# Will this change to a Trainium2 kernel pass its check?

The kernel runs 3 model parts in a row (bertb, ebf, cerebras) on the 8 cores of one Trainium2 chip. It is written with Tile and Bass and kept as a source tree under src/, which a build step joins into one file. The check builds it, runs it in the instruction-level simulator with the race detector on, and compares the outputs with a reference. The source before the change passes.

## The change

~~~diff
--- a/src/bertb/attend.py
+++ b/src/bertb/attend.py
@@ -19,7 +19,7 @@
         nc.tensor.wait_ge(att["mx"], j - 1)
     for b in range(2):
         key = 640 * half + 320 * b
-        op = nc.tensor.matmul(banks[:, b, 0:320], k.t[f"q{head}"][0:64, q : q + m], k.t[f"k{head}"][0:64, key : key + 320], start=True, stop=True)
+        op = nc.tensor.matmul(banks[:, b, 0:320], k.t[f"q{head}"][:, q : q + m], k.t[f"k{head}"][:, key : key + 320], start=True, stop=True)
     op.then_inc(att["sc"], 1)
     nc.vector.wait_ge(att["sc"], j + 1)
     nc.vector.tensor_reduce(k.t["pm"][0:m, j % 8 : j % 8 + 1], banks[:, :, 0:320], AX.XY, ALU.max).then_inc(att["mx"], 1)
@@ -109,7 +109,8 @@
     nc, s = k.nc, k.s
     nc.tensor.wait_ge(s.act, n.act)
     nc.tensor.wait_ge(s.dve, n.dve)
-    nc.tensor.wait_ge(s.pool, n.pool)
+    nc.tensor.wait_ge(s.pool, 12)
+    nc.scalar.preload_act_table_set("natural_log_exp_and_others")
     nc.scalar.wait_ge(s.pe, n.pe)
     nc.vector.wait_ge(s.pe, n.pe)
     nc.vector.memset(k.t["mixa"][:, T:], 0.0)
@@ -140,6 +141,7 @@
 def windows_of_a(k, n):
     nc, s, t = k.nc, k.s, k.t
     nc.gpsimd.wait_ge(s.att["mv"], 3)
+    nc.gpsimd.wait_ge(s.pool, n.pool)
     send = t["send"][0:64]
     nc.gpsimd.tensor_copy(send[:, :, 0:64], t["mixa"][:, 0:SEG0].rearrange("p (r q) -> p r q", r=8)).then_inc(s.pool, 1)
     segs = windows(t["mixa"], SEG0 - 4, 40).rearrange("p (g r) q -> p g r q", g=3)
--- a/src/bertb/ffn.py
+++ b/src/bertb/ffn.py
@@ -12,6 +12,7 @@
     nc, s, t = k.nc, k.s, k.t
     wo = [k.u[f"bertb_wo{h}"] for h in range(2)]
     nc.tensor.wait_ge(s.first["own"], 64)
+    nc.tensor.wait_ge(s.first["rows0"], 32)
     nc.tensor.wait_ge(s.att["mx"], 2 * 16)
     for i in ORDER:
         m = TILES[i][1]
--- a/src/bertb/load.py
+++ b/src/bertb/load.py
@@ -1,23 +1,23 @@
 from concourse import bass
 from src.bertb.config import D, SEG0, SEGS, WIN
 from src.bertb.plan import B_DOWN, B_O
-from src.common import vec
-def rows_act(k):
+def first_act(k):
     nc, s, rows = k.nc, k.s, k.t["rows0"]
+    for i, name in enumerate(("bertb_w_q", "bertb_w_k", "bertb_w_v")):
+        nc.scalar.dma_start(out=k.t["wraw"][:, i], in_=k.ins[name][:, :].rearrange("(k p) n -> p k n", p=128)).then_inc(s.first["wqkv"], 16)
     for i, name in enumerate(("bertb_b_q", "bertb_b_k", "bertb_b_v")):
         nc.scalar.dma_start(out=rows[0:1, 192 * i : 192 * i + 192], in_=bass.AP(k.ins[name], 0, [[192, 1], [1, 192]])).then_inc(s.first["row"], 16)
-    for col, name in ((B_O, "bertb_b_o"), (B_DOWN, "bertb_b_down")):
-        nc.scalar.dma_start(out=rows[0:1, col : col + D], in_=bass.AP(k.ins[name], 0, [[D, 1], [1, D]])).then_inc(s.first["row"], 16)
-    vec.load(nc, s, k.ins, k.t["vec_rows"])
-    for i, name in enumerate(("bertb_g_m", "bertb_b_m")):
-        nc.scalar.dma_start(out=k.t["gm_bm"][:, i, :], in_=bass.AP(k.ins[name], 0, [[0, 120], [1, D]])).then_inc(s.first["bcast"], 16)
 def first_sync(k):
-    nc, s, x = k.nc, k.s, k.ins["bertb_x"]
-    for i, name in enumerate(("bertb_w_q", "bertb_w_k", "bertb_w_v")):
-        nc.sync.dma_start(out=k.t["wraw"][:, i], in_=k.ins[name][:, :].rearrange("(k p) n -> p k n", p=128)).then_inc(s.first["wqkv"], 16)
-    tiles = x[:, :].rearrange("(t p) d -> p t d", p=128)
+    nc, s = k.nc, k.s
+    tiles = k.ins["bertb_x"][:, :].rearrange("(t p) d -> p t d", p=128)
     for i in range(5):
         nc.sync.dma_start(out=k.t["xs"][:, 2 * i : 2 * i + 2, :], in_=tiles[:, 2 * i : 2 * i + 2, :]).then_inc(s.first[f"x{i}"], 16)
+def rows_sync(k):
+    nc, s = k.nc, k.s
+    for col, name in ((B_O, "bertb_b_o"), (B_DOWN, "bertb_b_down")):
+        nc.sync.dma_start(out=k.t["rows0"][0:1, col : col + D], in_=bass.AP(k.ins[name], 0, [[D, 1], [1, D]])).then_inc(s.first["rows0"], 16)
+    for i, name in enumerate(("bertb_g_m", "bertb_b_m")):
+        nc.sync.dma_start(out=k.t["gm_bm"][:, i, :], in_=bass.AP(k.ins[name], 0, [[0, 120], [1, D]])).then_inc(s.first["bcast"], 16)
 def own_sync(k, pid):
     nc, s, x, own, pad = k.nc, k.s, k.ins["bertb_x"], k.t["own"], k.dram["xpad"]
     last = SEG0 + 256 * (SEGS - 1) - 4
--- a/src/bertb/output.py
+++ b/src/bertb/output.py
@@ -8,7 +8,4 @@
         for g in range(3):
             row = 512 + 256 * g + 32 * rank
             to_rank0(out[row : row + 32, :], y0[40 * g + 4 : 40 * g + 36, 1, :], "out0")
-        if rank == 0:
-            k.nc.gpsimd.wait_ge(k.s.rx["out0"], SENDS * sum(exchange.engines(r) for r in range(8)))
-        k.nc.gpsimd.wait_ge(k.s.tx, exchange.ARRIVED + SENDS * exchange.engines(rank))
 
--- a/src/bertb/plan.py
+++ b/src/bertb/plan.py
@@ -10,11 +10,11 @@
         ("xT", [128, 6, PAD], BF16, 15360),
         ("wraw", [128, 3, 6, 192], BF16, 30816),
         ("wab", [128, 3, 6, 128], BF16, 37728),
-        ("ka", [65, T], BF16, 42336),
-        ("kb", [65, T], BF16, 44896),
-        ("qa", [65, T], BF16, 47456),
+        ("ka", [128, T], BF16, 42336),
+        ("kb", [128, T], BF16, 44896),
+        ("qa", [128, T], BF16, 47456),
         ("qbn", [64, PAD], BF16, 50016),
-        ("qb", [65, 8 * HALF], BF16, 52608),
+        ("qb", [128, 8 * HALF], BF16, 52608),
         ("vab", [128, 10, 2, 128], BF16, 54080),
         ("recv", [128, 8, LOC], BF16, 59200),
         ("rows0", [1, 2496], BF16, 62144),
--- a/src/bertb/project.py
+++ b/src/bertb/project.py
@@ -3,27 +3,35 @@
 from src.bertb.plan import AB, RAW
 from src.common.types import ACT, ALU
 CHUNKS = ((0, 512), (512, 512), (1024, 256))
-SELECT = 16
+SELECT = 12
+def frames(k, n):
+    nc, s, t = k.nc, k.s, k.t
+    nc.gpsimd.wait_ge(s.pool, n.pool)
+    for name in ("qa", "ka", "kb", "qb"):
+        nc.gpsimd.memset(t[name][64:128, :], 0.0).then_inc(s.pool, 1)
+    nc.gpsimd.wait_ge(s.pool, n.pool + 4)
+    for head in range(2):
+        nc.gpsimd.memset(t["vab"][:, :, head, HEAD:], 1.0).then_inc(s.pool, 1)
+    nc.gpsimd.wait_ge(s.pool, n.pool + 6)
+    for name in ("ka", "kb"):
+        nc.gpsimd.memset(t[name][64:65, :], 1.0).then_inc(s.pool, 1)
+    return n._replace(pool=n.pool + 8)
 def select(k, n):
     nc, s, t = k.nc, k.s, k.t
     h, not_h = 0, 1
-    nc.vector.memset(t["ka"][64:65, :], 1.0).then_inc(s.dve, 1)
-    nc.vector.memset(t["kb"][64:65, :], 1.0).then_inc(s.dve, 1)
-    for head in range(2):
-        nc.vector.memset(t["vab"][:, :, head, HEAD:], 1.0).then_inc(s.dve, 1)
     raw = t["rows0"][0:1, RAW:AB].rearrange("p (i c) -> p i c", i=3)
     ab = t["rows0"][0:1, AB : AB + 384].rearrange("p (i c) -> p i c", i=3)
     par = t["par"]
     pairs = [(t["wab"][:, i], t["wraw"][:, i], 128) for i in range(3)] + [(ab, raw, 1)]
     nc.vector.wait_ge(s.dve, n.dve)
     nc.vector.wait_ge(s.first["wqkv"], 48)
-    nc.vector.wait_ge(s.first["row"], 80)
+    nc.vector.wait_ge(s.first["row"], 48)
     for out, src, p in pairs:
         nc.vector.tensor_scalar(out[:, :, 0:64], src[:, :, 0:64], par[0:p, not_h : not_h + 1], None, ALU.mult).then_inc(s.dve, 1)
     for out, src, p in pairs:
         nc.vector.tensor_copy(out[:, :, 64:128], src[:, :, 64:128]).then_inc(s.dve, 1)
     for i, (out, src, p) in enumerate(pairs):
-        nc.vector.wait_ge(s.dve, n.dve + 5 + i)
+        nc.vector.wait_ge(s.dve, n.dve + 1 + i)
         nc.vector.scalar_tensor_tensor(out[:, :, 0:64], src[:, :, 128:192], par[0:p, h : h + 1], out[:, :, 0:64], ALU.mult, ALU.add).then_inc(s.dve, 1)
     return n._replace(dve=n.dve + SELECT)
 def transposes(k, n, lo, hi):
@@ -47,7 +55,7 @@
 def groups_before(i):
     return i + 3 * (i // 4)
 def evacs(i):
-    return i // 2 + 1 + 3 * (i // 4)
+    return i // 2 + 1 + 3 * (i // 4) + (SELECT if i % 2 == 0 and i >= 4 else 0)
 def chunk(k, n, c):
     nc, s, t = k.nc, k.s, k.t
     lo, size = CHUNKS[c]
@@ -57,14 +65,14 @@
         g = 3 * c + j
         bank = 4 + g % 4
         pe = n.pe + done + g + 1
-        before = n._replace(act=n.act + done // 2 + g, dve=n.dve + done // 2 + g)
+        before = n._replace(act=n.act + done // 2 + g, dve=n.dve + SELECT + done // 2 + g)
         if j == 0:
             nc.tensor.wait_ge(s.act, before.act)
             nc.tensor.wait_ge(s.dve, before.dve)
         elif g >= 4:
             was = n.act + min(4 * ((g - 4) // 3) + 4, 10) // 2 + g - 3
             nc.tensor.wait_ge(s.act, was)
-            nc.tensor.wait_ge(s.dve, was - n.act + n.dve)
+            nc.tensor.wait_ge(s.dve, was - n.act + n.dve + SELECT)
         if j < 2:
             w = 1 - j
             ps = k.arena.bank(bank, 128, size)
@@ -94,11 +102,12 @@
             nc.scalar.copy(out[64:128], v[64:128]).then_inc(s.act, 1)
 def emit(k, n):
     k.nc.tensor.wait_ge(k.s.pool, 4)
-    k.nc.tensor.wait_ge(k.s.dve, n.dve)
     for c in range(3):
         transposes(k, n, 4 * c, min(4 * c + 4, 10))
+        if c == 0:
+            select(k, n._replace(dve=n.dve + 2))
         chunk(k, n, c)
-    return n._replace(pe=n.pe + 19, act=n.act + 14, dve=n.dve + 14)
+    return n._replace(pe=n.pe + 19, act=n.act + 14, dve=n.dve + 14 + SELECT)
 def half_of_b(k, n):
     nc, s, par = k.nc, k.s, k.t["par"]
     nc.vector.memset(k.t["qbn"][:, T:], 0.0).then_inc(s.dve, 1)
--- a/src/cerebras/output.py
+++ b/src/cerebras/output.py
@@ -1,13 +1,10 @@
 from src.cerebras.config import COLS
 from src.common import exchange
 SENDS = 2
-def send(k, n, sent):
+def send(k, n):
     k.nc.gpsimd.wait_ge(k.s.dve, n.dve)
     k.nc.gpsimd.wait_ge(k.s.act, n.act)
     for rank, to_rank0 in exchange.arms(k):
         for i in range(2):
             to_rank0(k.dram["y2"][128 * i : 128 * i + 128, COLS * rank : COLS * rank + COLS], k.t["y2"][:, i, :], "out2")
-        if rank == 0:
-            k.nc.gpsimd.wait_ge(k.s.rx["out2"], SENDS * sum(exchange.engines(r) for r in range(8)))
-        k.nc.gpsimd.wait_ge(k.s.tx, sent(rank) + SENDS * exchange.engines(rank))
 
--- a/src/cerebras/plan.py
+++ b/src/cerebras/plan.py
@@ -24,7 +24,7 @@
             ("qb_raw", [128, T], BF16, 12448),
             ("qb2", [128, 128], BF16, 12960),
             ("vc", [128, 2, T], BF16, 13216),
-            ("mask", [128, 3, T], BF16, 74048),
+            ("mask", [128, 3, T], BF16, 28320),
             ("prob2", [128, 3, T], BF16, 14240),
             ("prob2T", [128, 3, 2, 128], BF16, 15776),
             ("mix_own", [128, 384], BF16, 17312),
--- a/src/common/consts.py
+++ b/src/common/consts.py
@@ -17,8 +17,9 @@
             ("stat", [128, 32], F32, 3968),
         ],
     )
+def load_id(nc, s, t):
+    nc.sync.dma_start(out=t["pid"][:], in_=bass.AP(nc.partition_id_tensor, 0, [[0, 128], [1, 1]])).then_inc(s.first["pid"], 16)
 def emit(nc, s, n, t):
-    nc.sync.dma_start(out=t["pid"][:], in_=bass.AP(nc.partition_id_tensor, 0, [[0, 128], [1, 1]])).then_inc(s.first["pid"], 16)
     nc.vector.memset(t["vec_rows"][:], 0.0).then_inc(s.dve, 1)
     nc.vector.memset(t["ones"][:], 1.0).then_inc(s.dve, 1)
     nc.vector.memset(t["par"][:, 4:5], -0.5).then_inc(s.dve, 1)
--- a/src/common/exchange.py
+++ b/src/common/exchange.py
@@ -13,9 +13,17 @@
         mask = groups.get_dma_mask_from_physical(arm.pa.phys, phys)
         def send(out, in_, sem):
             k.nc.gpsimd.remote_dma(
-                out_ap=out, in_ap=in_, remote_sem=k.s.rx[sem], local_sem=k.s.tx, pid=to.pnc, routing_id=to.rid, dma_engine_mask=mask
+                out_ap=out, in_ap=in_, remote_sem=k.s.rx[sem], local_sem=k.s.sent, pid=to.pnc, routing_id=to.rid, dma_engine_mask=mask
             )
         yield rank, send
+def finish(k, broadcasts, sends):
+    for arm in k.nc.gpsimd.switch_core_id(n=128):
+        rank = arm.logical % N_CORE
+        if rank == 0:
+            for sem, count in sends:
+                k.nc.gpsimd.wait_ge(k.s.rx[sem], count * sum(engines(r) for r in range(N_CORE)))
+        k.nc.gpsimd.wait_ge(k.s.sent, engines(rank) * sum(count for _, count in sends))
+    k.nc.gpsimd.wait_ge(k.s.tx, ARRIVED * broadcasts)
 def engines(rank):
     return 16 if rank < 4 else 8
 
--- a/src/common/sems.py
+++ b/src/common/sems.py
@@ -10,9 +10,10 @@
     att: dict
     rx: dict
     tx: object
+    sent: object
 ATT = ("sc", "mx", "nm", "rw", "rc", "st", "ex", "av", "mv")
 RX = ("mix0", "key0", "key1", "val0", "val1", "hand", "mix2", "row2", "stat2", "sum2", "out0", "out1", "out2", "seg2")
-FIRST = ("pid", "wqkv", "x0", "x1", "x2", "x3", "x4", "vec", "row", "xpad", "own", "bcast", "pbpad", "row1", "row2", "vec2", "xs2", "ebf_bias0", "ebf_bias1")
+FIRST = ("pid", "wqkv", "x0", "x1", "x2", "x3", "x4", "vec", "row", "rows0", "xpad", "own", "bcast", "pbpad", "row1", "row2", "vec2", "xs2", "ebf_bias0", "ebf_bias1")
 def alloc(tc):
     new = tc.alloc_semaphore
     return Sems(
@@ -25,5 +26,6 @@
         att={k: new(f"att_{k}") for k in ATT},
         rx={k: new(f"rx_{k}") for k in RX},
         tx=new("tx"),
+        sent=new("sent"),
     )
 
--- a/src/common/vec.py
+++ b/src/common/vec.py
@@ -16,11 +16,11 @@
         c += n
     raise KeyError(name)
 def load(nc, s, ins, rows):
-    nc.scalar.wait_ge(s.dve, 1)
+    nc.sync.wait_ge(s.dve, 1)
     for name, n in COLUMNS:
         if name and name not in BY_CORE:
             c = column(name)
-            nc.scalar.dma_start(out=rows[c % 128 : c % 128 + n, c // 128, :], in_=bass.AP(ins[name], 0, [[128, n], [1, 128]])).then_inc(
+            nc.sync.dma_start(out=rows[c % 128 : c % 128 + n, c // 128, :], in_=bass.AP(ins[name], 0, [[128, n], [1, 128]])).then_inc(
                 s.first["vec"], 16
             )
 def transpose(nc, s, n, arena, rows, ident, vec, bank):
--- a/src/ebf/gate.py
+++ b/src/ebf/gate.py
@@ -4,13 +4,13 @@
 from src.common.vec import column
 from src.ebf.config import CH, EPS, LOC
 ORDER = tuple(range(12, 24)) + tuple(range(12))
-SUM_AT, SQ_AT = 18, 24
+SUM_AT = 18
 def up(k, n):
     nc, s, t = k.nc, k.s, k.t
     bias = cols(t["vec"], column("ebf_b_in"), 24)
     for i, h in enumerate(ORDER):
         if i == SUM_AT:
-            sum_channels(k, n, t["uT"], 4, n.act + 12)
+            sum_channels(k, n)
             center(k, n)
         w = k.u[f"ebf_in{h // 6}"]
         if h % 6 == 0:
@@ -25,15 +25,12 @@
         nc.scalar.wait_ge(s.pe, n.pe + i + 1 + (i >= SUM_AT))
         dst = t["uT"][:, h - 12, :] if h >= 12 else t["aT"][:, h, :]
         nc.scalar.activation(out=dst, in_=ps, func=ACT.Gelu_apprx_tanh, bias=bias[h]).then_inc(s.act, 1)
-    nc.tensor.wait_ge(s.dve, n.dve + 3)
-    sum_channels(k, n, t["sq"], 5, 0)
     scale(k, n)
-    return n._replace(pe=n.pe + 26, act=n.act + 24, dve=n.dve + 19, pool=n.pool + 1)
-def sum_channels(k, n, x, bank, act):
-    if act:
-        k.nc.tensor.wait_ge(k.s.act, act)
+    return n._replace(pe=n.pe + 27, act=n.act + 24, dve=n.dve + 20, pool=n.pool + 1)
+def sum_channels(k, n):
+    k.nc.tensor.wait_ge(k.s.act, n.act + 12)
     ones = k.t["ones"][:, 0:128]
-    accumulate(k.nc, k.arena.bank(bank, 128, LOC), [(ones, x[:, c, :]) for c in range(12)]).then_inc(k.s.pe, 1)
+    accumulate(k.nc, k.arena.bank(4, 128, LOC), [(ones, k.t["uT"][:, c, :]) for c in range(12)]).then_inc(k.s.pe, 1)
 def everywhere(stat):
     return stat.unsqueeze(1).broadcast_to([128, 12, LOC])
 def center(k, n):
@@ -46,17 +43,25 @@
     nc.vector.tensor_tensor(t["sq"][:], t["cT"][:], t["cT"][:], ALU.mult).then_inc(s.dve, 1)
 def scale(k, n):
     nc, s, t = k.nc, k.s, k.t
+    nc.tensor.wait_ge(s.dve, n.dve + 3)
+    var = k.arena.bank(5, LOC, 1)
+    accumulate(nc, var, [(t["sq"][:, c, :], t["ones"][:, 0:1]) for c in range(12)]).then_inc(s.pe, 1)
     nc.vector.wait_ge(s.pe, n.pe + 26)
-    nc.vector.tensor_scalar(t["mean_g"][:], k.arena.bank(5, 128, LOC), 1.0 / CH, EPS, ALU.mult, ALU.add).then_inc(s.dve, 1)
+    nc.vector.tensor_scalar(t["var_g"][:, 0:1], var, 1.0 / CH, EPS, ALU.mult, ALU.add).then_inc(s.dve, 1)
     nc.gpsimd.wait_ge(s.dve, n.dve + 4)
-    nc.gpsimd.tensor_tensor(t["rstd_g"][:], t["mean_g"][:], t["par"][:, 4:5].broadcast_to([128, LOC]), ALU.pow).then_inc(s.pool, 1)
+    nc.gpsimd.tensor_tensor(t["var_g"][:, 1:2], t["var_g"][:, 0:1], t["par"][0:LOC, 4:5], ALU.pow).then_inc(s.pool, 1)
     nc.vector.wait_ge(s.pool, n.pool + 1)
-    nc.vector.tensor_tensor(t["cT"][:], t["cT"][:], everywhere(t["rstd_g"][:]), ALU.mult).then_inc(s.dve, 1)
+    nc.vector.tensor_scalar(t["diag_g"][:], t["ident"][0:LOC, 0:LOC], t["var_g"][:, 1:2], None, ALU.mult).then_inc(s.dve, 1)
+    nc.tensor.wait_ge(s.dve, n.dve + 5)
+    rstd = k.arena.bank(4, 128, LOC)
+    accumulate(nc, rstd, [(t["ones_f"][0:LOC, :], t["diag_g"][:])]).then_inc(s.pe, 1)
+    nc.vector.wait_ge(s.pe, n.pe + 27)
+    nc.vector.tensor_tensor(t["cT"][:], t["cT"][:], everywhere(rstd), ALU.mult).then_inc(s.dve, 1)
     gain, bias = cols(t["vec"], column("ebf_g_s"), 12), cols(t["vec"], column("ebf_b_s"), 12)
-    nc.vector.wait_ge(s.dve, n.dve + 5)
+    nc.vector.wait_ge(s.dve, n.dve + 6)
     for c in range(12):
         nc.vector.tensor_scalar(t["uT"][:, c, :], t["cT"][:, c, :], gain[c], bias[c], ALU.mult, ALU.add).then_inc(s.dve, 1)
-    nc.vector.wait_ge(s.dve, n.dve + 17)
+    nc.vector.wait_ge(s.dve, n.dve + 18)
     for side, edge in ((2, slice(0, 4)), (3, slice(LOC - 4, LOC))):
         nc.vector.tensor_scalar(t["uT"][:, :, edge], t["uT"][:, :, edge], t["par"][:, side : side + 1], None, ALU.mult).then_inc(s.dve, 1)
 
--- a/src/ebf/hand.py
+++ b/src/ebf/hand.py
@@ -17,6 +17,7 @@
         op = nc.tensor.transpose(k.arena.bank16(0, 128, m, m * c), t["xhat3"][:, 128 * c : 128 * c + 128], t["ident"][0:m, 0:m])
     op.then_inc(s.pe, 1)
     nc.vector.wait_ge(s.pe, n.pe + 1)
+    nc.vector.wait_ge(s.tx, 80)
     nc.vector.tensor_copy(t["hand_own"][:].rearrange("p c q -> p (c q)"), k.arena.bank16(0, 128, 6 * m)).then_inc(s.dve, 1)
     nc.gpsimd.wait_ge(s.dve, n.dve + 4)
     exchange.gather(k, t["hand_all"][:].rearrange("p r c q -> p r (c q)"), t["hand_own"][:].rearrange("p c q -> p (c q)"), "hand", "R p f -> S p R f")
--- a/src/ebf/output.py
+++ b/src/ebf/output.py
@@ -1,13 +1,10 @@
 from src.common import exchange
 SENDS = 3
-def send(k, n, sent):
+def send(k, n):
     k.nc.gpsimd.wait_ge(k.s.dve, n.dve)
     k.nc.gpsimd.wait_ge(k.s.act, n.act)
     for rank, to_rank0 in exchange.arms(k):
         for g in range(3):
             row = 256 * g + 32 * rank
             to_rank0(k.dram["y1"][row : row + 32, :], k.t["y1"][32 * g : 32 * g + 32, :], "out1")
-        if rank == 0:
-            k.nc.gpsimd.wait_ge(k.s.rx["out1"], SENDS * sum(exchange.engines(r) for r in range(8)))
-        k.nc.gpsimd.wait_ge(k.s.tx, sent(rank) + SENDS * exchange.engines(rank))
 
--- a/src/ebf/plan.py
+++ b/src/ebf/plan.py
@@ -9,7 +9,7 @@
 PE_VALUES = PE_KEYS + 6
 PE_QUERIES = PE_VALUES + 2
 PE_GATE = PE_QUERIES + 6
-PE_CONV = PE_GATE + 26
+PE_CONV = PE_GATE + 27
 PE_GATE_OUT = PE_CONV + 3
 PE_ATTEND = PE_GATE_OUT + 6
 PE_PROJECT = PE_ATTEND + 2
@@ -34,10 +34,12 @@
             ("cT", [128, 12, LOC], BF16, 15392),
             ("sq", [128, 12, LOC], BF16, 18272),
             ("mean_g", [128, LOC], F32, 21152),
-            ("rstd_g", [128, LOC], F32, 21632),
+            ("var_g", [LOC, 2], F32, 21632),
+            ("diag_g", [LOC, LOC], F32, 27840),
             ("gated", [128, 12, MID], BF16, 22112),
             ("pairT", [128, 12, MID], BF16, 24576),
-            ("mT", [128, 12, OWN], BF16, 27040),
+            ("mT", [128, 12, OWN], BF16, 15392),
+            ("ones_f", [128, 128], F32, 27328),
             ("prob", [128, 2, D], BF16, 29344),
             ("probT", [128, 2, 6, 128], BF16, 32416),
             ("key_all", [128, 8, 6, OWN], BF16, 35648),
@@ -48,15 +50,15 @@
             ("key_own", [128, 6, OWN], BF16, 58496),
             ("value_own", [OWN, D], BF16, 59648),
             ("qT", [128, 6, LOC], BF16, 61184),
-            ("x2", [OWN, D], BF16, 62624),
-            ("xhat2", [OWN, D], BF16, 64160),
-            ("h2T", [128, 6, OWN], BF16, 65696),
-            ("hid1T", [128, 12, OWN], BF16, 66848),
-            ("y1", [OWN, D], BF16, 69152),
-            ("hand_all", [128, 8, 6, 32], BF16, 70688),
-            ("max_sum", [LOC, 24], F32, 73760),
-            ("sel", [LOC, OWN], BF16, 73856),
-            ("ha_own", [128, 6, OWN], BF16, 66848),
+            ("x2", [OWN, D], BF16, 62720),
+            ("xhat2", [OWN, D], BF16, 64256),
+            ("h2T", [128, 6, OWN], BF16, 65792),
+            ("hid1T", [128, 12, OWN], BF16, 66944),
+            ("y1", [OWN, D], BF16, 61184),
+            ("hand_all", [128, 8, 6, 32], BF16, 69248),
+            ("max_sum", [LOC, 24], F32, 27232),
+            ("sel", [LOC, OWN], BF16, 27040),
+            ("ha_own", [128, 6, OWN], BF16, 66944),
             ("xhat3", [32, D], BF16, 54080),
             ("hand_own", [128, 6, 32], BF16, 58496),
         ],
--- a/src/ebf/project.py
+++ b/src/ebf/project.py
@@ -43,6 +43,7 @@
     return n._replace(pe=n.pe + 2, dve=n.dve + 2, act=n.act + 1)
 def send(k, n):
     nc, s, t = k.nc, k.s, k.t
+    nc.gpsimd.wait_ge(s.tx, 16)
     for i in range(2):
         nc.gpsimd.wait_ge(s.dve, n.dve - 3 + i)
         nc.gpsimd.wait_ge(s.act, n.act - 3 + 2 * i)
--- a/src/ebf/taps.py
+++ b/src/ebf/taps.py
@@ -3,6 +3,7 @@
 from src.ebf.config import LOC, own
 def gate(k, n):
     k.nc.gpsimd.wait_ge(k.s.dve, n.dve)
+    k.nc.gpsimd.wait_ge(k.s.pool, n.pool)
     diagonals(k, "dg7", column("ebf_taps"), 7)
     return n._replace(pool=n.pool + 12)
 def merge(k, n):
@@ -12,8 +13,9 @@
     diagonals(k, "dg3", column("ebf_merge_taps"), 3)
     return n._replace(pool=n.pool + 13)
 def select(k, n):
+    k.nc.gpsimd.memset(k.t["ones_f"][:], 1.0).then_inc(k.s.pool, 1)
     k.nc.gpsimd.tensor_copy(k.t["sel"][:].rearrange("p (g q) -> p g q", g=3), own(k.t["ident"][0:LOC, 0:LOC])).then_inc(k.s.pool, 1)
-    return n._replace(pool=n.pool + 1)
+    return n._replace(pool=n.pool + 2)
 def diagonals(k, out, first, taps):
     t, shape = k.t, [128, taps, 128]
     for c in range(12):
--- a/src/schedule.py
+++ b/src/schedule.py
@@ -36,15 +36,17 @@
 def bertb(k, pid):
     nc, s, t = k.nc, k.s, k.t
     n = Counts()
+    consts.load_id(nc, s, t)
+    load.first_act(k)
     load.first_sync(k)
     n = consts.emit(nc, s, n, t)
-    load.rows_act(k)
+    load.rows_sync(k)
     load.own_sync(k, pid)
-    nc.sync.wait_ge(s.dve, 1)
+    vec.load(nc, s, k.ins, t["vec_rows"])
     cer_load.columns(k, pid)
     ebf_load.position_bias(k)
     stream.load(nc, s, [u for u in k.u.values() if u.after <= bertb_plan.PE_OUT])
-    n = project.select(k, n)
+    n = project.frames(k, n)
     n = project.emit(k, n)
     n = project.half_of_b(k, n)
     n = vec.transpose(nc, s, n, k.arena, t["vec_rows"], t["ident"], t["vec"], 0)
@@ -64,14 +66,14 @@
     ffn.up(k, n)
     n = ffn.down(k, before_up)
     n = ffn.norm_m(k, n)
-    output.send(k, n)
+    n = taps.select(k, n)
     return n
 def ebf(k, n, pid):
     n = norm_in.emit(k, n)
-    n = taps.select(k, n)
     n = ebf_project.keys(k, n)
     n = ebf_project.values(k, n)
     ebf_project.send(k, n)
+    output.send(k, n)
     n = ebf_project.queries(k, n)
     n = gate.up(k, n)
     n = conv.taps(k, n)
@@ -86,11 +88,11 @@
     before_up = n
     mlp.up(k, n)
     n = mlp.down(k, before_up)
-    sent = lambda rank: exchange.ARRIVED * 5 + output.SENDS * exchange.engines(rank)
-    ebf_output.send(k, n, sent)
+    n = hand.emit(k, n)
+    ebf_output.send(k, n)
+    return n
+def cerebras(k, n, pid):
     n = cer_load.masks(k, n)
-    return hand.emit(k, n)
-def cerebras(k, n, pid):
     cer_load.residual(k, pid)
     n = cer_project.gains(k, n)
     n = cer_project.emit(k, n)
@@ -100,8 +102,8 @@
     n = cer_mlp.up(k, n)
     n = cer_mlp.down(k, n)
     n = cer_mlp.total(k, n)
-    sent = lambda rank: exchange.ARRIVED * 11 + (output.SENDS + ebf_output.SENDS) * exchange.engines(rank)
-    cer_output.send(k, n, sent)
+    cer_output.send(k, n)
+    exchange.finish(k, 11, (("out0", output.SENDS), ("out1", ebf_output.SENDS), ("out2", cer_output.SENDS)))
 def store(tc, outs, dram):
     nc = tc.nc
     with tc.If(nc.partition_id() == 0):
~~~

## Review

The diff moves sends, selects and waits between phases in src/schedule.py. What order do the bertb, ebf and cerebras phases take before the change, and where do the calls touched by the diff stand?

~~~text
$ cat -n src/schedule.py | sed -n '1,80p'
1	from contextlib import ExitStack
2	from src.bertb import attend, ffn, load, output, project
3	from src.bertb import plan as bertb_plan
4	from src.cerebras import attend as cer_attend
5	from src.cerebras import load as cer_load
6	from src.cerebras import mlp as cer_mlp
7	from src.cerebras import out as cer_out
8	from src.cerebras import output as cer_output
9	from src.cerebras import plan as cer_plan
10	from src.cerebras import project as cer_project
11	from src.common import arena as A
12	from src.common import consts, exchange, sems, stream, vec
13	from src.common.kernel import Kernel
14	from src.common.types import BF16, Counts
15	from src.ebf import attend as ebf_attend
16	from src.ebf import conv, gate, hand, merge, mlp, norm_in, taps
17	from src.ebf import load as ebf_load
18	from src.ebf import output as ebf_output
19	from src.ebf import plan as ebf_plan
20	from src.ebf import project as ebf_project
21	def run(tc, ins, outs):
22	    nc = tc.nc
23	    with ExitStack() as stack:
24	        arena = A.Arena(nc, stack)
25	        t = consts.tensors(arena) | bertb_plan.tensors(arena) | ebf_plan.tensors(arena) | cer_plan.tensors(arena)
26	        shapes = {"y0": [1280, 768], "y1": [768, 768], "y2": [256, 1536], "y1_all": [256, 768], "xpad": [264, 768], "pbpad": [12, ebf_plan.PB]}
27	        dram = {name: nc.dram_tensor(f"{name}_rows", shape, BF16) for name, shape in shapes.items()}
28	        pid = nc.sync.partition_id()
29	        units = stream.place(arena, bertb_plan.units(ins) + ebf_plan.units(ins, dram["pbpad"], pid) + cer_plan.units(ins, pid))
30	        k = Kernel(nc, sems.alloc(tc), t, units, arena, ins, dram)
31	        with tc.tile_critical(name="stack", no_gpsimd_drain=True):
32	            n = bertb(k, pid)
33	            n = ebf(k, n, pid)
34	            cerebras(k, n, pid)
35	        store(tc, outs, dram)
36	def bertb(k, pid):
37	    nc, s, t = k.nc, k.s, k.t
38	    n = Counts()
39	    load.first_sync(k)
40	    n = consts.emit(nc, s, n, t)
41	    load.rows_act(k)
42	    load.own_sync(k, pid)
43	    nc.sync.wait_ge(s.dve, 1)
44	    cer_load.columns(k, pid)
45	    ebf_load.position_bias(k)
46	    stream.load(nc, s, [u for u in k.u.values() if u.after <= bertb_plan.PE_OUT])
47	    n = project.select(k, n)
48	    n = project.emit(k, n)
49	    n = project.half_of_b(k, n)
50	    n = vec.transpose(nc, s, n, k.arena, t["vec_rows"], t["ident"], t["vec"], 0)
51	    n = taps.gate(k, n)
52	    n = attend.emit(k, n)
53	    n = attend.windows_of_a(k, n)
54	    nc.gpsimd.wait_ge(s.att["mv"], len(attend.CHUNKS))
55	    nc.gpsimd.wait_ge(s.pool, n.pool)
56	    exchange.scatter(k, t["recv"][:], t["send"][:].rearrange("p r q -> p (r q)"), "mix0", "R p (S f) -> S p R f")
57	    n = taps.merge(k, n)
58	    n = ffn.project(k, n)
59	    nc.sync.wait_ge(s.pe, n.pe)
60	    ebf_load.rows(k)
61	    stream.load(nc, s, [u for u in k.u.values() if bertb_plan.PE_OUT < u.after <= ebf_plan.PE_CONV])
62	    n = ffn.norm_a(k, n)
63	    before_up = n
64	    ffn.up(k, n)
65	    n = ffn.down(k, before_up)
66	    n = ffn.norm_m(k, n)
67	    output.send(k, n)
68	    return n
69	def ebf(k, n, pid):
70	    n = norm_in.emit(k, n)
71	    n = taps.select(k, n)
72	    n = ebf_project.keys(k, n)
73	    n = ebf_project.values(k, n)
74	    ebf_project.send(k, n)
75	    n = ebf_project.queries(k, n)
76	    n = gate.up(k, n)
77	    n = conv.taps(k, n)
78	    k.nc.sync.wait_ge(k.s.dve, n.dve)
79	    cer_load.rows(k, pid)
80	    stream.load(k.nc, k.s, [u for u in k.u.values() if u.after > ebf_plan.PE_CONV])
~~~

The phases run in one critical section in the order bertb, ebf, cerebras; this shows up to line 80. The diff splits s.sent from s.tx in src/common/exchange.py and adds waits of 16 and 80 on s.tx. What increments s.tx per exchange, by how much, and what is ARRIVED?

~~~text
$ cat -n src/common/exchange.py | sed -n '1,60p'
1	from concourse import replica_groups as groups
2	N_CORE = 8
3	ARRIVED = 16
4	def scatter(k, out, in_, sem, pattern):
5	    k.nc.gpsimd.remote_dma_broadcast_einops(out, in_, remote_sem=k.s.rx[sem], local_sem=k.s.tx, rearrange=pattern)
6	def gather(k, out, in_, sem, pattern, **sizes):
7	    k.nc.gpsimd.remote_dma_broadcast_einops(out, in_, remote_sem=k.s.rx[sem], local_sem=k.s.tx, repeat=pattern, sizes=sizes or None)
8	def arms(k):
9	    for arm in k.nc.gpsimd.switch_core_id(n=128):
10	        rank = arm.logical % N_CORE
11	        phys = groups.logical_to_physical_core_id(arm.logical - rank)
12	        to = type(arm.pa).from_phys(phys)
13	        mask = groups.get_dma_mask_from_physical(arm.pa.phys, phys)
14	        def send(out, in_, sem):
15	            k.nc.gpsimd.remote_dma(
16	                out_ap=out, in_ap=in_, remote_sem=k.s.rx[sem], local_sem=k.s.tx, pid=to.pnc, routing_id=to.rid, dma_engine_mask=mask
17	            )
18	        yield rank, send
19	def engines(rank):
20	    return 16 if rank < 4 else 8
~~~

Lines 4-7 give both broadcast forms s.tx as local semaphore and lines 14-17 the per-core sends; ARRIVED is 16, though the increment itself is not shown. The plan hunk moves mT, max_sum, sel, hand_all, y1 and x2 of ebf and adds ones_f and diag_g. Which tiles and bounds share those bytes in src/ebf/plan.py?

~~~text
$ cat -n src/ebf/plan.py | sed -n '1,80p'
1	from concourse import bass
2	from src.bertb import plan as before
3	from src.common import arena as A
4	from src.common.stream import Unit, by_chunks
5	from src.common.types import BF16, F32
6	from src.ebf.config import D, LOC, MID, OWN
7	PE_NORM = before.PE_END
8	PE_KEYS = PE_NORM + 2
9	PE_VALUES = PE_KEYS + 6
10	PE_QUERIES = PE_VALUES + 2
11	PE_GATE = PE_QUERIES + 6
12	PE_CONV = PE_GATE + 26
13	PE_GATE_OUT = PE_CONV + 3
14	PE_ATTEND = PE_GATE_OUT + 6
15	PE_PROJECT = PE_ATTEND + 2
16	PE_MERGE = PE_PROJECT + 8
17	PE_NORM_M = PE_MERGE + 4
18	PE_UP = PE_NORM_M + 2
19	PE_DOWN = PE_UP + 12
20	PE_HAND = PE_DOWN + 1
21	PE_END = PE_HAND + 1
22	B_V, B_MERGE, B_DOWN = 0, 768, 1536
23	PB = 1552
24	def tensors(arena):
25	    diagonals = A.table(arena, A.DIAG, A.WORK, [("dg7", [128, 12, 7, 128], BF16, 0), ("dg3", [128, 12, 3, 128], BF16, 21504)])
26	    return diagonals | A.table(
27	        arena, A.WORK, A.END,
28	        [
29	            ("rows1", [1, 2304], BF16, 0),
30	            ("mixn", [128, D], BF16, 4608),
31	            ("mixT1", [128, 6, LOC], BF16, 6144),
32	            ("aT", [128, 12, LOC], BF16, 9632),
33	            ("uT", [128, 12, LOC], BF16, 12512),
34	            ("cT", [128, 12, LOC], BF16, 15392),
35	            ("sq", [128, 12, LOC], BF16, 18272),
36	            ("mean_g", [128, LOC], F32, 21152),
37	            ("rstd_g", [128, LOC], F32, 21632),
38	            ("gated", [128, 12, MID], BF16, 22112),
39	            ("pairT", [128, 12, MID], BF16, 24576),
40	            ("mT", [128, 12, OWN], BF16, 27040),
41	            ("prob", [128, 2, D], BF16, 29344),
42	            ("probT", [128, 2, 6, 128], BF16, 32416),
43	            ("key_all", [128, 8, 6, OWN], BF16, 35648),
44	            ("value_all", [128, 6, D], BF16, 44864),
45	            ("xhat", [LOC, D], BF16, 54080),
46	            ("haT", [128, 6, LOC], BF16, 55616),
47	            ("hgT", [128, 6, LOC], BF16, 57056),
48	            ("key_own", [128, 6, OWN], BF16, 58496),
49	            ("value_own", [OWN, D], BF16, 59648),
50	            ("qT", [128, 6, LOC], BF16, 61184),
51	            ("x2", [OWN, D], BF16, 62624),
52	            ("xhat2", [OWN, D], BF16, 64160),
53	            ("h2T", [128, 6, OWN], BF16, 65696),
54	            ("hid1T", [128, 12, OWN], BF16, 66848),
55	            ("y1", [OWN, D], BF16, 69152),
56	            ("hand_all", [128, 8, 6, 32], BF16, 70688),
57	            ("max_sum", [LOC, 24], F32, 73760),
58	            ("sel", [LOC, OWN], BF16, 73856),
59	            ("ha_own", [128, 6, OWN], BF16, 66848),
60	            ("xhat3", [32, D], BF16, 54080),
61	            ("hand_own", [128, 6, 32], BF16, 58496),
62	        ],
63	    )
64	def units(ins, pbpad, pid):
65	    w = lambda name, c0, c1: ins[f"ebf_w_{name}"][:, c0:c1].rearrange("(k p) n -> p k n", p=128)
66	    rows = lambda name, r0, r1: ins[f"ebf_w_{name}"][r0:r1, :].rearrange("(k p) n -> p k n", p=128)
67	    out = [
68	        Unit("ebf_k", [128, 6, D], by_chunks(w("k", 0, D), 3), PE_VALUES),
69	        Unit("ebf_v", [128, 6, D], by_chunks(w("v", 0, D), 3), PE_QUERIES),
70	        Unit("ebf_q", [128, 6, D], by_chunks(w("q", 0, D), 3), PE_GATE),
71	    ]
72	    for b, done in ((2, 6), (3, 12), (0, 18), (1, 25)):
73	        out.append(Unit(f"ebf_in{b}", [128, 6, D], by_chunks(w("in", D * b, D * b + D), 3), PE_GATE + done))
74	    for b in range(2):
75	        out.append(Unit(f"ebf_out{b}", [128, 6, D], by_chunks(rows("out", D * b, D * b + D), 3), PE_ATTEND))
76	    for b in range(2):
77	        window = lambda q: bass.AP(pbpad, pid * -32 + (736 - 256 * (2 - q) + 6 * b * PB), [[1, 40], [PB, 6], [1, D]])
78	        parts = [(slice(40 * q, 40 * q + 40), window(q)) for q in range(3)]
79	        out.append(Unit(f"ebf_bias{b}", [LOC, 6, D], parts[0:2], PE_ATTEND + b + 1, parts[2]))
80	    out.append(Unit("ebf_o", [128, 6, D], by_chunks(w("o", 0, D), 3), PE_MERGE))
~~~

The diff puts sel, max_sum, ones_f and diag_g between 27040 and 28320, vacated by mT, and mT at 15392 over cT, short of sq at 18272. Since the wait for the sends on s.sent now stands in finish, at the end, y0 could be overwritten during its send. Where does src/bertb/plan.py place y0, send, own and the rest?

~~~text
$ cat -n src/bertb/plan.py | sed -n '1,78p'
1	from concourse import bass
2	from src.bertb.config import D, HALF, LOC, T
3	from src.common import arena as A
4	from src.common.stream import Unit, by_chunks
5	from src.common.types import BF16, F32
6	PAD = T + 8
7	def tensors(arena):
8	    first = [
9	        ("xs", [128, 10, D], BF16, 0),
10	        ("xT", [128, 6, PAD], BF16, 15360),
11	        ("wraw", [128, 3, 6, 192], BF16, 30816),
12	        ("wab", [128, 3, 6, 128], BF16, 37728),
13	        ("ka", [65, T], BF16, 42336),
14	        ("kb", [65, T], BF16, 44896),
15	        ("qa", [65, T], BF16, 47456),
16	        ("qbn", [64, PAD], BF16, 50016),
17	        ("qb", [65, 8 * HALF], BF16, 52608),
18	        ("vab", [128, 10, 2, 128], BF16, 54080),
19	        ("recv", [128, 8, LOC], BF16, 59200),
20	        ("rows0", [1, 2496], BF16, 62144),
21	        ("own", [120, 2, D], BF16, 67136),
22	        ("gm_bm", [120, 2, D], BF16, 70208),
23	        ("pm", [128, 8], F32, 73280),
24	        ("nm", [128, 16], BF16, 73312),
25	        ("y0", [120, 2, D], BF16, 73568),
26	    ]
27	    over_xs = [
28	        ("pt", [128, 4, 512], BF16, 0),
29	        ("mixa", [64, PAD], BF16, 4096),
30	        ("send", [128, 8, LOC], BF16, 6688),
31	        ("rinv", [64, 512], F32, 9632),
32	        ("kept", [64, 2, 480], F32, 11680),
33	    ]
34	    ffn = [
35	        ("zhat", [120, 2, D], BF16, 15360),
36	        ("x1T", [128, 6, LOC], BF16, 18432),
37	        ("hidT", [128, 24, LOC], BF16, 20640),
38	        ("tmp", [120, 2, D], F32, 29472),
39	    ]
40	    return A.table(arena, A.WORK, A.END, first + over_xs + ffn)
41	PE_PROJECT, PE_VEC, PE_OUT, PE_NORM, PE_UP, PE_DOWN, PE_END = 0, 19, 22, 24, 28, 52, 57
42	ATT = {"sc": 32, "mx": 32, "nm": 16, "rw": 16, "rc": 5, "st": 50, "ex": 50, "av": 50, "mv": 5}
43	RAW, AB, B_O, B_DOWN = 0, 576, 960, 1728
44	def units(ins):
45	    wo, up, down = ins["bertb_w_o"], ins["bertb_w_up"], ins["bertb_w_down"]
46	    lo, hi = slice(0, 64), slice(64, 128)
47	    out = []
48	    for h in range(2):
49	        a = bass.AP(wo, 128 * h * D, [[D, 64], [192 * D, 4], [1, D]])
50	        b = bass.AP(wo, 64 * D, [[D, 64], [192 * D, 4], [1, D]])
51	        out.append(Unit(f"bertb_wo{h}", [128, 4, D], [(lo, a), (hi, b)], PE_NORM))
52	    for b in range(4):
53	        src = up[:, 768 * b : 768 * b + 768].rearrange("(k p) n -> p k n", p=128)
54	        out.append(Unit(f"bertb_up{b}", [128, 6, 768], by_chunks(src, 3), PE_UP + 6 * b + 6))
55	    for b in range(4):
56	        src = down[768 * b : 768 * b + 768, :].rearrange("(k p) n -> p k n", p=128)
57	        out.append(Unit(f"bertb_down{b}", [128, 6, D], by_chunks(src, 3), PE_DOWN + b + 1 + b // 3))
58	    return out
~~~

y0 ends at 73568+1*2*768*2=76640, so the old sel, max_sum and mask bytes lay in it and the new ones do not; hidT (20640 up to 29472) now lies under sel and ones_f. hand.py gains the wait of 80 on s.tx and runs before the send. Which waits does hand.py hold on gpsimd and vector?

~~~text
$ cat -n src/ebf/hand.py | sed -n '1,40p'
1	from src.common import exchange, norm
2	from src.common.mm import halves
3	from src.ebf.config import EPS
4	def emit(k, n):
5	    nc, s, t = k.nc, k.s, k.t
6	    m, x = 32, t["y1"][0:32, :]
7	    nc.gpsimd.wait_ge(s.dve, n.dve)
8	    nc.gpsimd.wait_ge(s.act, n.act)
9	    exchange.gather(k, k.dram["y1_all"][:, :], x, "seg2", "R p f -> S (R p) f")
10	    nc.vector.wait_ge(s.dve, n.dve)
11	    nc.vector.wait_ge(s.act, n.act)
12	    norm.stats(nc, s, n.dve, n.pool, halves(x), t["stat"], m, 0, EPS, t["par"])
13	    nc.scalar.wait_ge(s.pool, n.pool + 3)
14	    norm.normalize(nc, s, t["xhat3"][:], x, t["stat"], m, 0)
15	    nc.tensor.wait_ge(s.act, n.act + 1)
16	    for c in range(6):
17	        op = nc.tensor.transpose(k.arena.bank16(0, 128, m, m * c), t["xhat3"][:, 128 * c : 128 * c + 128], t["ident"][0:m, 0:m])
18	    op.then_inc(s.pe, 1)
19	    nc.vector.wait_ge(s.pe, n.pe + 1)
20	    nc.vector.tensor_copy(t["hand_own"][:].rearrange("p c q -> p (c q)"), k.arena.bank16(0, 128, 6 * m)).then_inc(s.dve, 1)
21	    nc.gpsimd.wait_ge(s.dve, n.dve + 4)
22	    exchange.gather(k, t["hand_all"][:].rearrange("p r c q -> p r (c q)"), t["hand_own"][:].rearrange("p c q -> p (c q)"), "hand", "R p f -> S p R f")
23	    return n._replace(dve=n.dve + 4, pool=n.pool + 3, act=n.act + 1, pe=n.pe + 1)
~~~

Line 9 of hand.py sends seg2 on s.tx before the new vector wait of 80 ahead of line 20, so seg2's increments may stand in for those of the key and value sends. What do the docs say of semaphore races, local_sem and the order of one queue's DMA completions?

~~~text
$ grep -rnE '[Ss]emaphore race|local_sem|race detector|in order|FIFO|out of order|increments? (by|each|per)|can meet|ambiguous' docs
(library or docs, not printed)
~~~

The doc hits that were shown, mainly trace-analysis.md and the engine pages, did not show how two sends on one semaphore are ordered or judged. The diff's waits of 16 and 80 need the complete list of broadcasts and their receivers' waits: which lines in src send on s.tx or wait on s.tx or s.rx?

~~~text
$ grep -rnE 's\.tx|exchange\.(gather|scatter)|gather\(k|scatter\(k|rx\[' src
src/ebf/output.py:11:            k.nc.gpsimd.wait_ge(k.s.rx["out1"], SENDS * sum(exchange.engines(r) for r in range(8)))
src/ebf/output.py:12:        k.nc.gpsimd.wait_ge(k.s.tx, sent(rank) + SENDS * exchange.engines(rank))
src/ebf/hand.py:9:    exchange.gather(k, k.dram["y1_all"][:, :], x, "seg2", "R p f -> S (R p) f")
src/ebf/hand.py:22:    exchange.gather(k, t["hand_all"][:].rearrange("p r c q -> p r (c q)"), t["hand_own"][:].rearrange("p c q -> p (c q)"), "hand", "R p f -> S p R f")
src/ebf/project.py:51:        exchange.gather(k, to, mine, f"key{i}", "R p f -> S p R f")
src/ebf/project.py:56:        exchange.gather(k, t["value_all"][:, :, part], t["value_own"][:, part], f"val{i}", "R (g i) f -> S (R i) g f", g=6)
src/ebf/attend.py:22:        nc.tensor.wait_ge(s.rx[f"key{h // 6}"], 16)
src/ebf/attend.py:53:        nc.tensor.wait_ge(s.rx[f"val{h // 6}"], 16)
src/schedule.py:56:    exchange.scatter(k, t["recv"][:], t["send"][:].rearrange("p r q -> p (r q)"), "mix0", "R p (S f) -> S p R f")
src/common/exchange.py:4:def scatter(k, out, in_, sem, pattern):
src/common/exchange.py:5:    k.nc.gpsimd.remote_dma_broadcast_einops(out, in_, remote_sem=k.s.rx[sem], local_sem=k.s.tx, rearrange=pattern)
src/common/exchange.py:6:def gather(k, out, in_, sem, pattern, **sizes):
src/common/exchange.py:7:    k.nc.gpsimd.remote_dma_broadcast_einops(out, in_, remote_sem=k.s.rx[sem], local_sem=k.s.tx, repeat=pattern, sizes=sizes or None)
src/common/exchange.py:16:                out_ap=out, in_ap=in_, remote_sem=k.s.rx[sem], local_sem=k.s.tx, pid=to.pnc, routing_id=to.rid, dma_engine_mask=mask
src/cerebras/output.py:11:            k.nc.gpsimd.wait_ge(k.s.rx["out2"], SENDS * sum(exchange.engines(r) for r in range(8)))
src/cerebras/output.py:12:        k.nc.gpsimd.wait_ge(k.s.tx, sent(rank) + SENDS * exchange.engines(rank))
src/cerebras/mlp.py:11:    nc.vector.wait_ge(s.rx["stat2"], 16)
src/cerebras/mlp.py:16:    nc.vector.wait_ge(s.rx["row2"], 16)
src/cerebras/mlp.py:75:    exchange.scatter(k, t["sum_all"][:].rearrange("p r (i c) -> p r i c", i=2), t["part"][:], "sum2", "R p i (S c) -> S p R i c")
src/cerebras/mlp.py:85:    nc.tensor.wait_ge(s.rx["sum2"], 16)
src/cerebras/project.py:10:    nc.vector.wait_ge(s.rx["hand"], 16)
src/cerebras/project.py:11:    nc.scalar.wait_ge(s.rx["hand"], 16)
src/cerebras/attend.py:37:    exchange.gather(k, t["mix_all"][:], t["mix_own"][:], "mix2", "R p f -> S p R f")
src/cerebras/load.py:32:    k.nc.sync.wait_ge(k.s.rx["seg2"], 16)
src/cerebras/out.py:13:    nc.tensor.wait_ge(s.rx["mix2"], 16)
src/cerebras/out.py:24:    exchange.gather(k, t["stat_all"][:].rearrange("p r i c -> p r (i c)"), t["stat_own"][:].rearrange("p i c -> p (i c)"), "stat2", "R p f -> S p R f")
src/cerebras/out.py:26:    exchange.gather(k, t["row_all"][:].rearrange("p r i c -> p r (i c)"), t["row_own"][:].rearrange("p i c -> p (i c)"), "row2", "R p f -> S p R f")
src/bertb/output.py:12:            k.nc.gpsimd.wait_ge(k.s.rx["out0"], SENDS * sum(exchange.engines(r) for r in range(8)))
src/bertb/output.py:13:        k.nc.gpsimd.wait_ge(k.s.tx, exchange.ARRIVED + SENDS * exchange.engines(rank))
src/bertb/ffn.py:24:    nc.tensor.wait_ge(s.rx["mix0"], 16)
~~~

The seg2 send at hand.py line 9 precedes the wait of 80. Which files and lines of lib/concourse define the semaphore race, and do any treat remote broadcasts or their local semaphore?

~~~text
$ grep -rnE '[Ss]emaphore race|SemaphoreRace|semaphore_race|sem_race|remote_dma_broadcast_einops|race.*local_sem|local_sem.*race' lib/concourse
(library or docs, not printed)
~~~

The src list shows the mix0, key and value sends ahead of seg2; of the waits on s.tx ahead of line 20, the diff takes out those of the output files and adds one of 16 ahead of the key sends; the lib grep pointed to race_detector.pyi line 42. Does that stub say when increments of successive sends on one semaphore count as a race?

~~~text
$ cat -n lib/concourse/race_detector.pyi | sed -n '1,75p'
(library or docs, not printed)
~~~

Lines 1-75 of the stub name the SemaphoreRace class and completion proofs, and do not say when successive sends race. Whether the 80 is safe depends on how one core's broadcasts complete. What do the library's lines say on the order of completions, prefix waits and partial counts of remote sends?

~~~text
$ grep -rnE 'SemaphoreRace|[Ss]emaphore race|complete[sd]? (out of|in) (issue )?order|same (ring|queue).*order|FIFO.*(ring|queue|descriptor)|still in flight|local_sem.*(incremented|increments|reaches|when|once|counts)|other (send|increment)s?.*(meet|satisf)' lib/concourse
(library or docs, not printed)
~~~

The grep pointed, among others, to sdma_sim.py line 16 and to tile.py lines 632-738. Does the simulator's text order completions of two broadcasts from one queue, so that 80 on s.tx could exclude seg2?

~~~text
$ cat -n lib/concourse/sdma_sim.py | sed -n '1,60p'
(library or docs, not printed)
~~~

Apart from the wait in src/ebf/output.py that the change removes, no kernel line printed so far holds seg2's increments back until the earlier sends are complete, so s.tx can likely reach 80 with seg2 counted. Another memory risk is y0 and y1, whose sends are waited for only in finish. Does src/cerebras/plan.py place any tile over 61184 to 62720 or above 73568?

~~~text
$ cat -n src/cerebras/plan.py | sed -n '1,60p'
1	from concourse import bass
2	from src.common import arena as A
3	from src.common.stream import Unit, by_chunks
4	from src.common.types import BF16, F32
5	from src.cerebras.config import COLS, D, HID, T
6	from src.ebf import plan as before
7	PE_PROJECT = before.PE_END
8	PE_ATTEND = PE_PROJECT + 6
9	PE_OUT = PE_ATTEND + 9
10	PE_NORM = PE_OUT + 2
11	PE_UP = PE_NORM + 4
12	PE_DOWN = PE_UP + 6
13	PE_SUM = PE_DOWN + 8
14	PE_END = PE_SUM + 1
15	B_V, B_O, B_DOWN = 0, 256, 448
16	def tensors(arena):
17	    return A.table(
18	        arena, A.WORK, A.END,
19	        [
20	            ("hT", [128, 12, T], BF16, 0),
21	            ("rows2", [1, 640], BF16, 9632),
22	            ("kc", [128, 2, T], BF16, 10912),
23	            ("qa2", [128, T], BF16, 11936),
24	            ("qb_raw", [128, T], BF16, 12448),
25	            ("qb2", [128, 128], BF16, 12960),
26	            ("vc", [128, 2, T], BF16, 13216),
27	            ("mask", [128, 3, T], BF16, 74048),
28	            ("prob2", [128, 3, T], BF16, 14240),
29	            ("prob2T", [128, 3, 2, 128], BF16, 15776),
30	            ("mix_own", [128, 384], BF16, 17312),
31	            ("xs2", [128, 2, COLS], BF16, 18080),
32	            ("row_own", [128, 2, COLS], BF16, 18848),
33	            ("stat_own", [128, 2, 6], F32, 19616),
34	            ("soft", [128, 8], F32, 19680),
35	            ("mix_all", [128, 8, 384], BF16, 19712),
36	            ("row_all", [128, 8, 2, COLS], BF16, 25856),
37	            ("stat_all", [128, 8, 2, 6], F32, 32000),
38	            ("xhat4", [128, 2, D], BF16, 32416),
39	            ("h4T", [128, 12, T], BF16, 38560),
40	            ("hid4T", [128, 6, T], BF16, 44704),
41	            ("part", [128, 2, D], BF16, 47776),
42	            ("sum_all", [128, 8, 2 * COLS], BF16, 53920),
43	            ("y2", [128, 2, COLS], BF16, 60064),
44	        ],
45	    )
46	def units(ins, pid):
47	    heads = slice(None)
48	    out = []
49	    for i, name in enumerate("kqv"):
50	        w = ins[f"cerebras_w_{name}"]
51	        a = w[:, bass.ds(pid % 2 * 256, 128)].rearrange("(k p) n -> p k n", p=128)
52	        b = w[:, 128:256].rearrange("(k p) n -> p k n", p=128)
53	        out.append(Unit(f"cerebras_{name}", [128, 12, 256], [((heads, heads, slice(0, 128)), a), ((heads, heads, slice(128, 256)), b)], PE_PROJECT + 2 * i + 2))
54	    rows = lambda name: ins[f"cerebras_w_{name}"][:, :].rearrange("(k p) n -> p k n", p=128)
55	    out.append(Unit("cerebras_o", [128, 12, COLS], by_chunks(rows("o"), 6), PE_NORM))
56	    for b in range(2):
57	        out.append(Unit(f"cerebras_up{b}", [128, 6, HID], by_chunks(rows("up")[:, 6 * b : 6 * b + 6], 3), PE_DOWN))
58	    for b in range(2):
59	        out.append(Unit(f"cerebras_down{b}", [128, 6, 768], by_chunks(rows("down")[:, :, 768 * b : 768 * b + 768], 3), PE_DOWN + 4 * b + 4))
60	    return out
~~~

With mask at 28320, as the diff places it, no tile in the cerebras table reaches y1 or y0: with COLS at 192, as 18848 minus 18080 over four implies, y2 ends at 60064+768=60832. No line read closes the wait of 80. Open are hidT under sel, mT over cT, the select counts and tensor row ranges. What does the check report?

## Verdict

1. The change gives the sends of out0, out1 and out2 their own semaphore s.sent, moves the waits after them into finish at the end, and adds waits of 16 and 80 on s.tx. 2. src/common/exchange.py 4-7 give each broadcast s.tx; ARRIVED is 16. mix0 (schedule.py 56), key0, key1, val0 and val1 (ebf/project.py 51 and 56) make 5*16=80. 3. hand.py 20 writes hand_own at 58496, where key_own lies (ebf/plan.py 48, 61). Before, ebf/output.py 12 held gpsimd until the whole count was in, ahead of seg2. 4. Now the vector engine waits for 80 before line 20, but gpsimd has already issued seg2 on s.tx at line 9, so up to 96 can arrive. Increments of seg2 can likely replace those of a key or value send. Keys received from other cores do not show that the own sends are complete. This risk weighs most and likely fires. 5. The wait of 16 in send has mix0 alone ahead of it, so it is sound. 6. y0 (73568 to 76640) and y1 (61184 to 62720) are free of cerebras tiles; mask at 28320 lies under row_all, whose writers likely follow mix2. 7. Open, weighed as less likely: sel and ones_f over hidT, mT over cT, and the select counts of project.py.

Forecast: semaphore race.

## The check

~~~text
tile_stack_bertb_ebf_cerebras.py: 41 modules, 1861 lines
E   concourse.bass_interp.WorkerRaceCondition: Worker process crashed during simulation: 1 (exit code 1), 2 (exit code 1), 3 (exit code 1), 4 (exit code 1), 5 (exit code 1), 6 (exit code 1), 7 (exit code 1), 8 (exit code 1)
E   Worker 1 raised bass_rust.SemaphoreRace: DVE (I-3936) waits for semaphore $156 tx >= 80, which can be met by Pool (I-2006) (incremented it to 32), Pool (I-2009) (incremented it to 48), Pool (I-2012) (incremented it to 64), Pool (I-2013) (incremented it to 80) and also by Pool (I-2009) (incremented it to 48), Pool (I-2012) (incremented it to 64), Pool (I-2013) (incremented it to 80), Pool (I-3912) (incremented it to 96): on hardware the wait may pass after either.
E   (The other workers' errors are in this exception's `raised`, and on stderr.)
1 failed
~~~

## Finding the cause

The check names the DVE wait of 80 on tx, met either by four Pool sends ending at 80 or by a set ending with I-3912 at 96. A gpsimd wait ahead of the seg2 send would order it. In src/common/norm.py, which engine gives the three pool increments that scalar awaits?

~~~text
$ grep -rnE 'def |nc\.|s\.pool' src/common/norm.py
4:def stats(nc, s, dve, pool, x, stat, m, base, eps, par, shift=True):
7:        nc.vector.bn_stats(out=st[:, i, :], in_=x[:, i, :]).then_inc(s.dve, 1)
8:    nc.vector.wait_ge(s.dve, dve + 2)
9:    nc.vector.bn_aggr(out=stat[0:m, base + MEAN : base + VAR + 1], in_=st).then_inc(s.dve, 1)
13:        nc.gpsimd.wait_ge(s.pool, pool + 2)
14:        nc.gpsimd.tensor_scalar(col(SHIFT), col(MEAN), col(RSTD), -1.0, ALU.mult, ALU.mult).then_inc(s.pool, 1)
15:def rstd(nc, s, dve, pool, stat, m, base, eps, par):
17:    nc.gpsimd.wait_ge(s.dve, dve)
18:    nc.gpsimd.tensor_scalar(col(VAR), col(VAR), eps, None, ALU.add).then_inc(s.pool, 1)
19:    nc.gpsimd.wait_ge(s.pool, pool + 1)
20:    nc.gpsimd.tensor_tensor(col(RSTD), col(VAR), par[0:m, 4:5], ALU.pow).then_inc(s.pool, 1)
21:def normalize(nc, s, out, x, stat, m, base):
23:    nc.scalar.activation(out=out, in_=x, func=ACT.Identity, bias=col(SHIFT), scale=col(RSTD)).then_inc(s.act, 1)
~~~

norm.py lines 13-20 put all three pool increments on gpsimd, and scalar line 13, tensor line 15 and vector line 19 of hand.py carry that order to the copy. Do the other workers in check.log raise the same wait, or is a second one named?

~~~text
$ grep -rnE 'raised|Race|can be met' check.log
29:bass_rust.SemaphoreRace: DVE (I-3936) waits for semaphore $156 tx >= 80, which can be met by Pool (I-2006) (incremented it to 32), Pool (I-2009) (incremented it to 48), Pool (I-2012) (incremented it to 64), Pool (I-2013) (incremented it to 80) and also by Pool (I-2009) (incremented it to 48), Pool (I-2012) (incremen
43:bass_rust.SemaphoreRace: DVE (I-3936) waits for semaphore $156 tx >= 80, which can be met by Pool (I-2006) (incremented it to 32), Pool (I-2009) (incremented it to 48), Pool (I-2012) (incremented it to 64), Pool (I-2013) (incremented it to 80) and also by Pool (I-2009) (incremented it to 48), Pool (I-2012) (incremen
57:bass_rust.SemaphoreRace: DVE (I-3936) waits for semaphore $156 tx >= 80, which can be met by Pool (I-2006) (incremented it to 32), Pool (I-2009) (incremented it to 48), Pool (I-2012) (incremented it to 64), Pool (I-2013) (incremented it to 80) and also by Pool (I-2009) (incremented it to 48), Pool (I-2012) (incremen
71:bass_rust.SemaphoreRace: DVE (I-3936) waits for semaphore $156 tx >= 80, which can be met by Pool (I-2006) (incremented it to 32), Pool (I-2009) (incremented it to 48), Pool (I-2012) (incremented it to 64), Pool (I-2013) (incremented it to 80) and also by Pool (I-2009) (incremented it to 48), Pool (I-2012) (incremen
85:bass_rust.SemaphoreRace: DVE (I-3936) waits for semaphore $156 tx >= 80, which can be met by Pool (I-2006) (incremented it to 32), Pool (I-2009) (incremented it to 48), Pool (I-2012) (incremented it to 64), Pool (I-2013) (incremented it to 80) and also by Pool (I-2009) (incremented it to 48), Pool (I-2012) (incremen
99:bass_rust.SemaphoreRace: DVE (I-3936) waits for semaphore $156 tx >= 80, which can be met by Pool (I-2006) (incremented it to 32), Pool (I-2009) (incremented it to 48), Pool (I-2012) (incremented it to 64), Pool (I-2013) (incremented it to 80) and also by Pool (I-2009) (incremented it to 48), Pool (I-2012) (incremen
113:bass_rust.SemaphoreRace: DVE (I-3936) waits for semaphore $156 tx >= 80, which can be met by Pool (I-2006) (incremented it to 32), Pool (I-2009) (incremented it to 48), Pool (I-2012) (incremented it to 64), Pool (I-2013) (incremented it to 80) and also by Pool (I-2009) (incremented it to 48), Pool (I-2012) (increme
127:bass_rust.SemaphoreRace: DVE (I-3936) waits for semaphore $156 tx >= 80, which can be met by Pool (I-2006) (incremented it to 32), Pool (I-2009) (incremented it to 48), Pool (I-2012) (incremented it to 64), Pool (I-2013) (incremented it to 80) and also by Pool (I-2009) (incremented it to 48), Pool (I-2012) (increme
141:E   concourse.bass_interp.WorkerRaceCondition: Worker process crashed during simulation: 1 (exit code 1), 2 (exit code 1), 3 (exit code 1), 4 (exit code 1), 5 (exit code 1), 6 (exit code 1), 7 (exit code 1), 8 (exit code 1)
[cut]
~~~

check.log shows the same DVE wait of 80 in each of the eight worker reports it lists. The patch moves the wait onto gpsimd ahead of the seg2 send. Does the check pass when seg2 cannot start before the five earlier sends are complete?

The message names a DVE wait for tx >= 80 that Pool sends can meet in two ways, one with I-3912, which brings tx to 96. The DVE wait is the line the change added at src/ebf/hand.py after the wait for s.pe. Ahead of it, line 9 of the same file issues the seg2 broadcast on gpsimd with s.tx as local semaphore (src/common/exchange.py 6-7), so I-3912 is likely seg2. Five sends give 5*16=80, and seg2 makes 96 possible before the copy into hand_own, which shares 58496 with key_own. Increments of seg2 can then stand for those of a key send still reading key_own. The old gpsimd wait in src/ebf/output.py came before seg2; the change removed it.

~~~diff
--- a/src/ebf/hand.py
+++ b/src/ebf/hand.py
@@ -6,6 +6,7 @@
     m, x = 32, t["y1"][0:32, :]
     nc.gpsimd.wait_ge(s.dve, n.dve)
     nc.gpsimd.wait_ge(s.act, n.act)
+    nc.gpsimd.wait_ge(s.tx, 80)
     exchange.gather(k, k.dram["y1_all"][:, :], x, "seg2", "R p f -> S (R p) f")
     nc.vector.wait_ge(s.dve, n.dve)
     nc.vector.wait_ge(s.act, n.act)
@@ -17,7 +18,6 @@
         op = nc.tensor.transpose(k.arena.bank16(0, 128, m, m * c), t["xhat3"][:, 128 * c : 128 * c + 128], t["ident"][0:m, 0:m])
     op.then_inc(s.pe, 1)
     nc.vector.wait_ge(s.pe, n.pe + 1)
-    nc.vector.wait_ge(s.tx, 80)
     nc.vector.tensor_copy(t["hand_own"][:].rearrange("p c q -> p (c q)"), k.arena.bank16(0, 128, 6 * m)).then_inc(s.dve, 1)
     nc.gpsimd.wait_ge(s.dve, n.dve + 4)
     exchange.gather(k, t["hand_all"][:].rearrange("p r c q -> p r (c q)"), t["hand_own"][:].rearrange("p c q -> p (c q)"), "hand", "R p f -> S p R f")
~~~

The semaphore race on tx should be gone, because gpsimd waits for 80 while five sends alone are issued, and the copy into hand_own follows through the pool, act and pe counts. The check likely passes; the overlaps of sel with hidT and mT with cT were not read to the end.

~~~text
tile_stack_bertb_ebf_cerebras.py: 41 modules, 1861 lines
Relative error of output 0 in the simulator: 3.541e-03
Relative error of output 1 in the simulator: 5.658e-03
Relative error of output 2 in the simulator: 6.309e-03
1 passed
~~~

The fix was run again with one part left out at a time (lines of the changed kernel):
- src/ebf/hand.py:9: needed; without it: E   concourse.bass_interp.WorkerRaceCondition: Worker process crashed during simulation: 1 (exit code 1), 3 (exit code 1), 4 (exit code 1), 5 (exit code 1), 6 (exit code 1), 7 (exit code 1), 8 (exit c
- src/ebf/hand.py:20: not needed, the check passes without it.

What is left of the fix, which passes:

~~~diff
--- a/src/ebf/hand.py
+++ b/src/ebf/hand.py
@@ -6,6 +6,7 @@
     m, x = 32, t["y1"][0:32, :]
     nc.gpsimd.wait_ge(s.dve, n.dve)
     nc.gpsimd.wait_ge(s.act, n.act)
+    nc.gpsimd.wait_ge(s.tx, 80)
     exchange.gather(k, k.dram["y1_all"][:, :], x, "seg2", "R p f -> S (R p) f")
     nc.vector.wait_ge(s.dve, n.dve)
     nc.vector.wait_ge(s.act, n.act)
~~~

## Why

In the changed src/ebf/hand.py the vector engine waits for s.tx to reach 80 before it copies into hand_own, placed at 58496 like key_own. Five broadcasts (mix0, key0, key1, val0, val1) at 16 each make 80, but gpsimd issues seg2 on s.tx in a line above that wait. SemaphoreRace reported that four Pool sends ending at 80 can meet it, or three of them and I-3912 at 96; that I-3912 is seg2 is inferred from order and count. With a gpsimd wait for 80 ahead of seg2 the check passes, with or without the vector wait; with neither, workers crash. No run shows key_own overwritten. In these runs the vector wait for 80 failed while gpsimd issued seg2 without waiting for all five; what held, as before the change, was a gpsimd wait on s.tx covering them, ahead of seg2.

Read before the verdict: src/schedule.py:1-80, src/common/exchange.py:1-60, src/ebf/plan.py:1-80, src/bertb/plan.py:1-78, src/ebf/hand.py:1-40, lib/concourse/race_detector.pyi:1-75, lib/concourse/sdma_sim.py:1-60, src/cerebras/plan.py:1-60.
